# Will this change to a Trainium2 kernel pass its check?

The kernel runs 3 model parts in a row (internvit, dcn, santa) on the 8 cores of one Trainium2 chip. It is written with Tile and Bass and kept as a source tree under src/, which a build step joins into one file. The check builds it, runs it in the instruction-level simulator with the race detector on, and compares the outputs with a reference. The source before the change passes.

## The change

~~~diff
--- a/src/common/consts.py
+++ b/src/common/consts.py
@@ -2,16 +2,19 @@
 from src.common.kinds import ALU, BF16, F32, P
 DIMS = (512, 1024)
 def buffers(first, last):
-    out = [Buf("identity", [P, P], BF16, first, last), Buf("eps", [P, 2], F32, first, last), Buf("ones", [1, P], BF16, first, last)]
+    out = [Buf("identity", [P, P], BF16, first, last), Buf("eps", [P, 2], F32, first, last), Buf("ones", [2, P], BF16, first, last)]
+    out += [Buf("minus_second", [P, 1], F32, first, last)]
     return out + [Buf(f"mean{d}", [P, P], BF16, first, last) for d in DIMS]
 class Consts:
     def __init__(self, nc, sb):
         self.identity, self.eps, self.ones = sb["identity"], sb["eps"], sb["ones"]
+        self.minus_second = sb["minus_second"]
         nc.gpsimd.memset(self.ones[:], 1.0)
         nc.gpsimd.memset(self.identity[:], 0.0)
         nc.gpsimd.affine_select(
             out=self.identity[:], in_=self.identity[:], compare_op=ALU.not_equal, fill=1.0, base=0, pattern=[[-1, P]], channel_multiplier=1
         )
+        nc.vector.tensor_scalar(self.minus_second[:], self.identity[:, 1:2], -1.0, None, ALU.mult)
         nc.vector.memset(self.eps[:, 0:1], 1e-6)
         nc.vector.memset(self.eps[:, 1:2], 1e-5)
         self.mean = {d: sb[f"mean{d}"] for d in DIMS}
--- a/src/common/exchange.py
+++ b/src/common/exchange.py
@@ -1,6 +1,8 @@
 from contextlib import contextmanager
 from src.common.rank import CORES, GROUP
 from src.common.routes import Route, arms
+def pieces(chunks):
+    return range(chunks // 2), range(chunks // 2, chunks)
 class Exchange:
     def __init__(self, tc):
         self.tc, self.cc, self.left = tc, None, None
@@ -26,6 +28,10 @@
         self.cc.wait_inc(sem, inc, acquire=[out])
     def gather(self, out, mine, pattern="R p f -> S p R f"):
         self._broadcast(out, mine, repeat=pattern)
+    def gather_piece(self, out, mine, piece):
+        at = pieces(mine.shape[1])[piece]
+        chunks = slice(at.start, at.stop)
+        self.gather(out[:, :, chunks, :], mine[:, chunks, :], "R p c t -> S p R c t")
     def scatter(self, out, mine, pattern="R p S f -> S p R f"):
         self._broadcast(out, mine, rearrange=pattern)
     def swap(self, landing, mine, slots=False):
--- a/src/common/spread.py
+++ b/src/common/spread.py
@@ -1,7 +1,8 @@
-def split(env, parts, rows):
-    env.nc.vector.tensor_copy(parts[:, 0], rows)
-    env.nc.vector.tensor_sub(parts[:, 1], rows, parts[:, 0])
+from src.common.kinds import ALU
+PARTS = 2
+def split(env, parts, rows, scratch):
+    env.nc.vector.tensor_copy(scratch, rows)
+    env.nc.vector.scalar_tensor_tensor(parts, scratch, env.consts.minus_second[:PARTS], rows, ALU.mult, ALU.add)
 def spread(env, out, parts):
-    for i, part in enumerate(parts):
-        env.nc.tensor.matmul(out, env.consts.ones[:], part, start=i == 0, stop=i == 1)
+    env.nc.tensor.matmul(out, env.consts.ones[:], parts, start=True, stop=True)
 
--- a/src/dcn/first.py
+++ b/src/dcn/first.py
@@ -1,6 +1,6 @@
 from src.common import evac
+from src.common.exchange import pieces
 from src.common.kinds import ALU, ds
-from src.common.matmul import accumulate
 def fold(env, name):
     for i in (0, 1):
         top = env.sb[f"{name}_{i}"]
@@ -17,23 +17,19 @@
     return ap.rearrange("p (q h) t -> p q (h t)", h=2)
 def bias_plus_one(env):
     env.nc.vector.tensor_scalar(env.sb["dcn_bc0p1"][:], env.vectors.cols("dcn_b_c0"), 1.0, None, ALU.add)
-def columns(env, weight, m, ring):
-    nc, sb = env.nc, env.sb
-    ps = ring.next([128, 8, 64])
-    first = accumulate(nc, ps[:], [(env.stream.chunk(weight, c)[:, m * 128 : (m + 1) * 128], sb["dcn_xT"][:, :, c, :]) for c in range(8)])
-    if m == 0:
-        env.order.mark(weight, first)
-    return ps
-def deep(env, ring):
-    for m in (0, 1):
-        ps = columns(env, "dcn_wd1", m, ring)
-        for out in for_both(env, "dcn_hid1", m):
-            evac.relu(env.nc, "act", out, by_pairs(ps[:]), env.vectors.col("dcn_b_d1", m))
-def cross(env, ring):
-    nc, sb = env.nc, env.sb
-    for m in (0, 1):
-        ps = columns(env, "dcn_wc0", m, ring)
-        for out in for_both(env, "dcn_x1", m):
-            bias, own = sb["dcn_bc0p1"][:, m : m + 1], by_pairs(sb["dcn_own"][:, m])
-            nc.vector.scalar_tensor_tensor(out, by_pairs(ps[:]), bias, own, ALU.add, ALU.mult)
+class Columns:
+    def __init__(self, env, weight, m, ring):
+        self.env, self.weight, self.m, self.ps = env, weight, m, ring.next([128, 8, 64])
+    def multiply(self, piece):
+        for c in pieces(8)[piece]:
+            lhsT = self.env.stream.chunk(self.weight, c)[:, self.m * 128 : (self.m + 1) * 128]
+            self.env.nc.tensor.matmul(self.ps[:], lhsT, self.env.sb["dcn_xT"][:, :, c, :], start=c == 0, stop=c == 7)
+def deep(env, group):
+    for out in for_both(env, "dcn_hid1", group.m):
+        evac.relu(env.nc, "act", out, by_pairs(group.ps[:]), env.vectors.col("dcn_b_d1", group.m))
+def cross(env, group):
+    sb, m = env.sb, group.m
+    for out in for_both(env, "dcn_x1", m):
+        bias, own = sb["dcn_bc0p1"][:, m : m + 1], by_pairs(sb["dcn_own"][:, m])
+        env.nc.vector.scalar_tensor_tensor(out, by_pairs(group.ps[:]), bias, own, ALU.add, ALU.mult)
 
--- a/src/dcn/flow.py
+++ b/src/dcn/flow.py
@@ -6,11 +6,15 @@
 from src.santa.config import MINE
 def columns(env):
     ring, sb = env.banks.ring("dcn"), env.sb
+    groups = {w: [first.Columns(env, w, m, ring) for m in (0, 1)] for w in ("dcn_wd1", "dcn_wc0")}
+    for group in groups["dcn_wd1"] + groups["dcn_wc0"]:
+        group.multiply(0)
     first.own_columns(env)
-    first.deep(env, ring)
-    env.exchange.scatter(sb["dcn_hid1r"][:], sb["dcn_hid1"][:])
-    first.cross(env, ring)
-    env.exchange.scatter(sb["dcn_x1r"][:], sb["dcn_x1"][:])
+    for w, empty, name in (("dcn_wd1", first.deep, "hid1"), ("dcn_wc0", first.cross, "x1")):
+        for group in groups[w]:
+            group.multiply(1)
+            empty(env, group)
+        env.exchange.scatter(sb[f"dcn_{name}r"][:], sb[f"dcn_{name}"][:])
     back.finish_second(env)
     y0 = results.FirstHalfOfY0(env)
     for q in (0, 1):
--- a/src/internvit/back.py
+++ b/src/internvit/back.py
@@ -6,23 +6,23 @@
 def first_half(env):
     banks = env.banks.ids("iv_mlp")
     second, up = Project(env, 1, env.banks.ring("iv_second")), mlp.Up(env, 0, banks)
-    up.multiply(0)
-    up.multiply(1)
+    for m in range(4):
+        up.multiply(m, 0)
+    up.multiply(0, 1)
     up.spread(banks[4:6])
-    for m in (0, 1):
-        up.norm(m)
-    for m in (2, 3):
-        up.multiply(m)
+    up.norm(0)
+    for m in (1, 2, 3):
+        up.multiply(m, 1)
         up.norm(m)
     second.project(0)
     second.project(1)
-    second.send()
+    second.x1()
     env.stream.enter("iv_down0", depth=8, after=["iv_xgall1"], upto="sa_wup_7")
-    mlp.down(env, 0, banks[5:] + banks[:1], range(0, 2))
+    mlp.down(env, 0, banks[5:] + banks[:3], range(0, 4))
     second.mean()
-    mlp.down(env, 0, banks[1:3], range(2, 4))
+    mlp.down(env, 0, banks[3:5], range(4, 6))
     second.variance()
-    mlp.down(env, 0, banks[3:5] + banks[:3], range(4, 8))
+    mlp.down(env, 0, (banks[5], banks[0]), range(6, 8), ("dve", "dve"))
     send_part(env, 0)
     second.keep()
 def second_half(env):
@@ -36,7 +36,8 @@
     for m in range(4):
         up.norm(m)
     finish.scale(env, 0, finish.total(env, 0, env.banks.ring("iv_small")))
-    env.exchange.gather(env.sb["dcn_xT"][:], env.sb["iv_yT0"][:], "R p c t -> S p R c t")
+    for piece in (0, 1):
+        env.exchange.gather_piece(env.sb["dcn_xT"][:], env.sb["iv_yT0"][:], piece)
     mlp.down(env, 1, banks)
     send_part(env, 1)
     warm.keep(env, banks[2], 5, env.sb["iv_hid1_0"][:])
--- a/src/internvit/front.py
+++ b/src/internvit/front.py
@@ -5,12 +5,12 @@
     def __init__(self, env, half, ring):
         self.env, self.half, self.ring, self.ps = env, half, ring, []
     def project(self, part):
+        sb, half = self.env.sb, self.half
         self.ps.append(self.ring.next([128, 4, 64]))
-        proj.project(self.env, self.half, self.ps[part], part)
-    def send(self):
-        sb, half = self.env.sb, self.half
-        self.env.exchange.gather(sb[f"iv_xgall{half}"][:], sb[f"iv_xg{half}"][:], "R p c t -> S p R c t")
-        proj.keep(self.env, half, self.ps, "xb", "x1")
+        proj.project(self.env, half, self.ps[part], part)
+        self.env.exchange.gather_piece(sb[f"iv_xgall{half}"][:], sb[f"iv_xg{half}"][:], part)
+    def x1(self):
+        proj.keep(self.env, self.half, self.ps, "xb", "x1")
     def mean(self):
         self.statistics = proj.Statistics(self.env, self.half, self.ring)
         self.statistics.mean()
@@ -70,8 +70,7 @@
         env.stream.enter("iv_attend0", depth=8, after=["iv_mixr0"], upto="dcn_wd3_2")
     else:
         env.stream.enter("iv_up0", depth=8, after=["iv_mixr1"], upto="sa_wup_4")
-def send_first(env, first):
-    first.send()
+def load_behind_first(env):
     env.stream.enter("iv_attend0", depth=8, after=["iv_xgall0"], upto="dcn_wd3_5")
 def attention(env, units, steps, folds):
     first = Project(env, 0, units)
@@ -81,7 +80,7 @@
         17: [lambda: send_mix(env, 0)],
         20: [lambda: proj.residual(env, 0, units)],
         22: [lambda: first.project(0)],
-        23: [lambda: first.project(1), lambda: send_first(env, first)],
+        23: [lambda: first.project(1), first.x1, lambda: load_behind_first(env)],
         25: [first.mean],
         27: [first.variance],
         28: [first.keep, lambda: proj.residual(env, 1, units)],
--- a/src/internvit/mlp.py
+++ b/src/internvit/mlp.py
@@ -1,6 +1,6 @@
 from src.common import evac
 from src.common.kinds import ALU
-from src.common.matmul import accumulate
+from src.common.exchange import pieces
 from src.common.pipeline import Group
 from src.common.spread import spread
 from src.internvit.config import CHUNKS
@@ -11,28 +11,29 @@
     def __init__(self, env, half, banks):
         self.env, self.half = env, half
         self.ps = [env.banks.take(b, [128, 512]) for b in banks[:4]]
-    def multiply(self, m):
-        xg = self.env.sb[f"iv_xgall{self.half}"]
-        cols = slice(m * 128, (m + 1) * 128)
-        accumulate(self.env.nc, self.ps[m][:], [(self.env.stream.chunk("iv_wup", c)[:, cols], xg[:, :, c, :]) for c in range(CHUNKS)])
+    def multiply(self, m, part=None):
+        xg, cols = self.env.sb[f"iv_xgall{self.half}"], slice(m * 128, (m + 1) * 128)
+        for c in range(CHUNKS) if part is None else pieces(CHUNKS)[part]:
+            lhsT = self.env.stream.chunk("iv_wup", c)[:, cols]
+            self.env.nc.tensor.matmul(self.ps[m][:], lhsT, xg[:, :, c, :], start=c == 0, stop=c == CHUNKS - 1)
     def spread(self, banks):
         env = self.env
         for k, (name, bank) in enumerate(zip(("iv_mean", "iv_inv_m"), banks)):
             ps = env.banks.take(bank, [128, 8, 64])
-            spread(env, ps[:], [env.sb[f"iv_stats{self.half}"][:, :, i, k, :] for i in (0, 1)])
+            spread(env, ps[:], env.sb[f"iv_stats{self.half}"][:, :, k, :])
             env.nc.scalar.copy(env.sb[name][:], ps[:].rearrange("p r t -> p (r t)"))
     def norm(self, m):
         sb, pre = self.env.sb, self.env.sb[f"iv_pre{m % 2}"][:]
         self.env.nc.vector.scalar_tensor_tensor(pre, sb["iv_mean"][:], sb["iv_coef"][:, m, 0:1], self.ps[m][:], ALU.mult, ALU.add)
         self.env.nc.vector.tensor_mul(pre, pre, sb["iv_inv_m"][:])
         evac.gelu(self.env, sb[f"iv_hid{self.half}_{m}"][:], pre, sb["iv_coef"][:, m, 1:2])
-def down(env, half, banks, chunks=range(CHUNKS)):
+def down(env, half, banks, chunks=range(CHUNKS), engines=("dve", "act")):
     nc, sb = env.nc, env.sb
     part, groups = sb[f"iv_part{half}"], []
     hid = [sb[f"iv_hid{half}_{k}"][:] for k in range(4)]
     for n in chunks:
         pairs = [(env.stream.chunk("iv_wdown", k)[:, n * 128 : (n + 1) * 128], hid[k]) for k in range(4)]
-        engine, out = "act" if n % 2 else "dve", part[:, :, n, :]
+        engine, out = engines[n % 2], part[:, :, n, :]
         def empty(ps, engine=engine, out=out):
             return evac.copy(nc, engine, out, ps.rearrange("p (s t) -> p s t", t=64))
         groups.append(Group([128, 512], [(ALL, pairs)], engine, empty, part[:]))
--- a/src/internvit/plan.py
+++ b/src/internvit/plan.py
@@ -61,9 +61,9 @@
     out += halves("iv_x1", [128, 8, 64], BF16, proj, normed)
     out += halves("iv_c", [128, 8, 64], BF16, proj, normed)
     out += halves("iv_sq", [128, 8, 64], BF16, proj, normed)
-    out += halves("iv_row", [1, 3, 64], F32, proj, normed)
-    out += halves("iv_parts", [1, 2, 2, 64], BF16, proj, down)
-    out += halves("iv_stats", [1, 8, 2, 2, 64], BF16, ("iv_values", "iv_proj1"), up)
+    out += halves("iv_row", [2, 3, 64], F32, proj, normed)
+    out += halves("iv_parts", [2, 2, 2, 64], BF16, proj, down)
+    out += halves("iv_stats", [2, 8, 2, 64], BF16, ("iv_values", "iv_proj1"), up)
     out += halves("iv_xg", [128, 8, 64], BF16, proj, down)
     out += halves("iv_xgall", [128, 8, 8, 64], BF16, ("iv_values", "iv_proj1"), up)
     for m in range(4):
--- a/src/internvit/proj.py
+++ b/src/internvit/proj.py
@@ -1,7 +1,7 @@
 from src.common.kinds import ALU, BF16, repeat
 from src.common.matmul import accumulate
 from src.common.norms import rstd
-from src.common.spread import split
+from src.common.spread import PARTS, split
 from src.common.tokens import OWN
 from src.common.transpose import turn
 from src.internvit.config import CHUNKS, EPS
@@ -47,8 +47,8 @@
     def variance(self):
         env, sb, half = self.env, self.env.sb, self.half
         self._mean(1, self.sq)
-        env.nc.scalar.copy(self.row[:, 0], self.ps[0:1, 0, :])
-        rstd(env, self.row[:, 1], self.ps[0:1, 1, :], EPS, self.row[:, 2])
-        split(env, self.parts, self.row[:, 0:2])
-        env.exchange.gather(sb[f"iv_stats{half}"][:], self.parts, "R p i k t -> S p R i k t")
+        env.nc.scalar.copy(self.row[:, 0], self.ps[0:PARTS, 0, :])
+        rstd(env, self.row[:, 1], self.ps[0:PARTS, 1, :], EPS, self.row[:, 2])
+        split(env, self.parts[:, 0], self.row[:, 0:2], self.parts[:, 1])
+        env.exchange.gather(sb[f"iv_stats{half}"][:], self.parts[:, 0], "R p k t -> S p R k t")
 
--- a/src/santa/norm.py
+++ b/src/santa/norm.py
@@ -1,6 +1,6 @@
 from src.common import halves
 from src.common.kinds import repeat
-from src.common.spread import split, spread
+from src.common.spread import PARTS, split, spread
 from src.dcn.norm import sides
 from src.santa.config import EPS, HALF, MINE, OWN, PAIR
 def tokens(env, chunks=slice(None)):
@@ -29,7 +29,7 @@
             out = self.squares[:].rearrange("p s t -> p (s t)")
             self.nc.tensor.matmul(out, self.weights, self.sb["sa_sq"][:, m, :], start=m == 0, stop=m == HALF - 1)
         for i, ps in enumerate((self.means, self.squares)):
-            self.nc.scalar.copy(stats[:, i, :], ps[0:1].rearrange("p s t -> p (s t)"))
+            self.nc.scalar.copy(stats[:, i, :], ps[0:PARTS].rearrange("p s t -> p (s t)"))
     def send(self):
         self.env.exchange.gather(self.sb["sa_statsr"][:], self.sb["sa_stats"][:], "R p k t -> S p R k t")
 class Spread:
@@ -39,10 +39,10 @@
     def combine(self):
         mine, other = (self.sb["sa_statsr"][:, h::2].rearrange("p q k t -> p k q t") for h in (0, 1))
         halves.combine(self.env, self.rows[:, 0], self.rows[:, 1], self.sb["sa_scratch"][:], mine, other, EPS)
-        split(self.env, self.parts[:], self.rows[:])
+        split(self.env, self.parts[:, 0], self.rows[:], self.parts[:, 1])
     def spread(self, ring):
         ps = ring.next([128, 2, 4, PAIR])
-        spread(self.env, ps[:].rearrange("p k q t -> p (k q t)"), [self.parts[:, i].rearrange("p k q t -> p (k q t)") for i in (0, 1)])
+        spread(self.env, ps[:].rearrange("p k q t -> p (k q t)"), self.parts[:, 0].rearrange("p k q t -> p (k q t)"))
         self.nc.vector.tensor_copy(self.sb["sa_inv"][:], ps[:, 0])
         self.nc.vector.tensor_copy(self.sb["sa_total"][:], ps[:, 1])
 
--- a/src/santa/plan.py
+++ b/src/santa/plan.py
@@ -15,11 +15,11 @@
         Buf("sa_hall", [128, 8, 8, 50], BF16, "dcn_deep2", "sa_up"),
         Buf("sa_c", [128, 8, 48], BF16, "sa_norm", "sa_norm"),
         Buf("sa_sq", [128, 8, 48], BF16, "sa_norm", "sa_norm"),
-        Buf("sa_stats", [1, 2, 48], F32, "sa_norm", "sa_finish"),
-        Buf("sa_statsr", [1, 8, 2, 48], F32, "dcn_deep2", "sa_up"),
-        Buf("sa_scratch", [1, 2, 4, 48], F32, "sa_norm", "sa_up"),
-        Buf("sa_rows", [1, 2, 4, 48], F32, "sa_norm", "sa_up"),
-        Buf("sa_rows_parts", [1, 2, 2, 4, 48], BF16, "sa_norm", "sa_up"),
+        Buf("sa_stats", [2, 2, 48], F32, "sa_norm", "sa_finish"),
+        Buf("sa_statsr", [2, 8, 2, 48], F32, "dcn_deep2", "sa_up"),
+        Buf("sa_scratch", [2, 2, 4, 48], F32, "sa_norm", "sa_up"),
+        Buf("sa_rows", [2, 2, 4, 48], F32, "sa_norm", "sa_up"),
+        Buf("sa_rows_parts", [2, 2, 2, 4, 48], BF16, "sa_norm", "sa_up"),
         Buf("sa_total", [128, 4, 48], F32, "sa_up", "sa_up"),
         Buf("sa_inv", [128, 4, 48], F32, "sa_up", "sa_up"),
         Buf("sa_coef", [128, 8, 2], F32, "sa_up", "sa_up"),
--- a/src/schedule.py
+++ b/src/schedule.py
@@ -52,12 +52,12 @@
 def layers(env):
     sb, meet = env.sb, env.exchange.open
     units, steps = front.keys_and_values(env)
-    with meet([sb[n][:] for n in ("iv_mixr0", "iv_xgall0", "iv_stats0", "iv_mixr1")], 4, "first"):
+    with meet([sb[n][:] for n in ("iv_mixr0", "iv_xgall0", "iv_stats0", "iv_mixr1")], 5, "first"):
         folds = [lambda: dcn_first.fold(env, "dcn_wd1"), lambda: dcn_first.fold(env, "dcn_wc0"), lambda: dcn_first.bias_plus_one(env)]
         front.attention(env, units, steps, folds)
-    with meet([sb[n][:] for n in ("iv_xgall1", "iv_stats1", "iv_recv0")], 3, "second"):
+    with meet([sb[n][:] for n in ("iv_xgall1", "iv_stats1", "iv_recv0")], 4, "second"):
         back.first_half(env)
-    with meet([sb[n][:] for n in ("dcn_xT", "iv_recv1", "dcn_hid1r", "dcn_x1r")], 4, "third"):
+    with meet([sb[n][:] for n in ("dcn_xT", "iv_recv1", "dcn_hid1r", "dcn_x1r")], 5, "third"):
         back.second_half(env)
         y0 = dcn_flow.columns(env)
     env.order.mark("third left", env.exchange.left)
~~~

## Review

The diff splits gathers into pieces and raises the counts handed to exchange.open from 4, 3, 4 to 5, 4, 5. How does src/common/exchange.py open a meeting, wait, increment and release, and what does _broadcast do with a sliced tile and a sliced destination?

~~~text
$ cat -n src/common/exchange.py | sed -n '1,60p'
1	from contextlib import contextmanager
2	from src.common.rank import CORES, GROUP
3	from src.common.routes import Route, arms
4	class Exchange:
5	    def __init__(self, tc):
6	        self.tc, self.cc, self.left = tc, None, None
7	    @contextmanager
8	    def open(self, landing, transfers, stream):
9	        with self.tc.collective(replica_groups=GROUP, shared_outs=landing, sems=transfers + 1, stream=stream) as self.cc:
10	            self.used, self.sources, self.counted = 0, [], 0
11	            yield
12	            assert self.used == transfers, (self.used, transfers)
13	            if len(self.sources) > self.counted:
14	                self.leave()
15	    def leave(self):
16	        new, self.counted = self.sources[self.counted :], len(self.sources)
17	        inc = len(new) * self.tc.nc.gpsimd.remote_dma_broadcast_local_sem_inc
18	        self.left = self.cc.wait_inc(self.cc.sems[0], inc, acquire_for_writing=new, block_collective=True)
19	    def next_sem(self):
20	        self.used += 1
21	        return self.cc.sems[self.used]
22	    def _broadcast(self, out, mine, **form):
23	        sem = self.next_sem()
24	        inc = self.cc.remote_dma_broadcast_einops(out, mine, remote_sem=sem, local_sem=self.cc.sems[0], **form)
25	        self.sources.append(mine)
26	        self.cc.wait_inc(sem, inc, acquire=[out])
27	    def gather(self, out, mine, pattern="R p f -> S p R f"):
28	        self._broadcast(out, mine, repeat=pattern)
29	    def scatter(self, out, mine, pattern="R p S f -> S p R f"):
30	        self._broadcast(out, mine, rearrange=pattern)
31	    def swap(self, landing, mine, slots=False):
32	        sem = self.next_sem()
33	        for arm, rank in arms(self.tc):
34	            to, out = Route(arm, rank ^ 1), landing[:, rank % 2, :] if slots else landing
35	            self.cc.remote_dma(out, mine, remote_sem=sem, pid=to.pid, routing_id=to.routing_id, dma_engine_mask=to.engines)
36	            self.cc.wait_inc(sem, Route(arm, rank, rank ^ 1).engines.bit_count(), acquire=[landing])
37	    def send_to_zero(self, pieces, whole):
38	        sem = self.next_sem()
39	        for arm, rank in arms(self.tc):
40	            to = Route(arm, 0)
41	            for out, mine in pieces(rank):
42	                self.cc.remote_dma(out, mine, remote_sem=sem, pid=to.pid, routing_id=to.routing_id, dma_engine_mask=to.engines)
43	            if rank == 0:
44	                arrivals = [Route(arm, 0, sender).engines.bit_count() * len(list(pieces(sender))) for sender in range(CORES)]
45	                self.cc.wait_inc(sem, sum(arrivals), acquire=[whole])
~~~

exchange.py hands transfers + 1 to collective and asserts used == transfers; each broadcast takes its own semaphore, so the counts 5, 4, 5 rest on the calls in the meetings. The diff drops order.mark of both dcn weights and changes banks and rings; where are marks, rings, bank ids and stream.enter set or read across src/?

~~~text
$ grep -rnE 'order\.|banks\.(ids|ring|take)|stream\.enter|"iv_second"|"iv_mlp"|"iv_small"|exchange\.(gather|scatter|swap|leave|send)' src
src/internvit/proj.py:53:        env.exchange.gather(sb[f"iv_stats{half}"][:], self.parts, "R p i k t -> S p R i k t")
src/internvit/mlp.py:13:        self.ps = [env.banks.take(b, [128, 512]) for b in banks[:4]]
src/internvit/mlp.py:21:            ps = env.banks.take(bank, [128, 8, 64])
src/internvit/front.py:12:        self.env.exchange.gather(sb[f"iv_xgall{half}"][:], sb[f"iv_xg{half}"][:], "R p c t -> S p R c t")
src/internvit/front.py:25:    turns, mms = env.banks.ring("iv_turned"), env.banks.ring("iv_qkv")
src/internvit/front.py:26:    warm.keep(env, env.banks.ids("iv_warm")[0], 14, env.sb["iv_x1"][:, 0:512])
src/internvit/front.py:28:    units.plain = env.banks.ring("iv_early_scores")
src/internvit/front.py:64:        units.plain = env.banks.ring("iv_scores")
src/internvit/front.py:68:    env.exchange.scatter(sb[f"iv_mixr{half}"][:], sb["iv_mixT"][:, half])
src/internvit/front.py:70:        env.stream.enter("iv_attend0", depth=8, after=["iv_mixr0"], upto="dcn_wd3_2")
src/internvit/front.py:72:        env.stream.enter("iv_up0", depth=8, after=["iv_mixr1"], upto="sa_wup_4")
src/internvit/front.py:75:    env.stream.enter("iv_attend0", depth=8, after=["iv_xgall0"], upto="dcn_wd3_5")
src/internvit/front.py:96:    warm.keep(env, env.banks.ids("iv_warm")[0], 5, env.sb["iv_mixT"][:, 0])
src/internvit/plan.py:11:    "iv_mlp": (0, 1, 2, 3, 4, 5),
src/internvit/plan.py:12:    "iv_small": (6, 7),
src/internvit/plan.py:13:    "iv_second": (6, 7, 4),
src/internvit/scores.py:16:        self.plain, self.shifted, self.mixed = (env.banks.ring(f"iv_{use}") for use in ("scores", "shifted", "mixed"))
src/internvit/back.py:5:    env.exchange.scatter(env.sb[f"iv_recv{half}"][:], env.sb[f"iv_part{half}"][:].rearrange("p s n t -> p s (n t)"))
src/internvit/back.py:7:    banks = env.banks.ids("iv_mlp")
src/internvit/back.py:8:    second, up = Project(env, 1, env.banks.ring("iv_second")), mlp.Up(env, 0, banks)
src/internvit/back.py:20:    env.stream.enter("iv_down0", depth=8, after=["iv_xgall1"], upto="sa_wup_7")
src/internvit/back.py:29:    banks = env.banks.ids("iv_mlp")
src/internvit/back.py:38:    finish.scale(env, 0, finish.total(env, 0, env.banks.ring("iv_small")))
src/internvit/back.py:39:    env.exchange.gather(env.sb["dcn_xT"][:], env.sb["iv_yT0"][:], "R p c t -> S p R c t")
src/internvit/back.py:44:    finish.scale(env, 1, finish.total(env, 1, env.banks.ring("y0_1")))
src/schedule.py:41:    env.stream.enter("load", depth=8, upto="dcn_wc1_15")
src/schedule.py:63:    env.order.mark("third left", env.exchange.left)
src/dcn/first.py:25:        env.order.mark(weight, first)
src/dcn/norm.py:48:        self.env.exchange.swap(sb["dcn_statsr"][:], stats[:])
src/dcn/flow.py:8:    ring, sb = env.banks.ring("dcn"), env.sb
src/dcn/flow.py:11:    env.exchange.scatter(sb["dcn_hid1r"][:], sb["dcn_hid1"][:])
src/dcn/flow.py:13:    env.exchange.scatter(sb["dcn_x1r"][:], sb["dcn_x1"][:])
src/dcn/flow.py:21:    ring, norm = env.banks.ring("dcn"), Norm(env, env.banks.ring("dcn_small"))
src/dcn/flow.py:22:    env.stream.enter("dcn_deep2", depth=8, behind="third left", upto="sa_wdown_3")
src/dcn/rest.py:18:    env.exchange.swap(env.sb["dcn_hid2s"][:], hid2, slots=True)
src/common/warm.py:4:    ps = env.banks.take(bank, [128, 512])
src/common/banks.py:26:        return self.banks.take(bank, shape, dtype)
src/common/stream.py:40:                self.env.order.hold(section, behind)
src/common/pipeline.py:15:        tiles = [self.env.banks.take(b, groups[0].shape) for b in banks[: len(groups)]]
src/results.py:15:        self.env, self.ring, self.turned = env, env.banks.ring("y0_0"), []
(58 lines in all)
~~~

The grep showed iv_mlp as banks 0 to 5 and iv_second as 6, 7, 4 in src/internvit/plan.py, so bank 4 is in both lists, while the diff puts down on banks[3:5] between second.mean and second.variance. What does src/common/banks.py do when a bank with a live tile is taken again?

~~~text
$ cat -n src/common/banks.py | sed -n '1,50p'
1	from src.common.kinds import F32, size_of
2	BANK_BYTES, COUNT = 2048, 8
3	class Banks:
4	    def __init__(self, pool, *plans):
5	        self.pool, self.taken = pool, 0
6	        self.plan = {use: ids for plan in plans for use, ids in plan.items()}
7	        assert len(self.plan) == sum(map(len, plans)), "two uses of one name"
8	        assert all(0 <= i < COUNT for ids in self.plan.values() for i in ids)
9	    def take(self, bank, shape, dtype=F32):
10	        n = size_of(dtype)
11	        for d in shape[1:]:
12	            n *= d
13	        assert n <= BANK_BYTES
14	        self.taken += 1
15	        return self.pool.tile(list(shape), dtype, name=f"bank{bank}_{self.taken}", tag=f"bank{bank}", offset=bank * BANK_BYTES)
16	    def ids(self, use):
17	        return self.plan[use]
18	    def ring(self, use):
19	        return Ring(self, self.plan[use])
20	class Ring:
21	    def __init__(self, banks, ids):
22	        self.banks, self.ids, self.turn = banks, ids, 0
23	    def next(self, shape, dtype=F32):
24	        bank = self.ids[self.turn % len(self.ids)]
25	        self.turn += 1
26	        return self.banks.take(bank, shape, dtype)
~~~

The two lists that share bank 4 were printed as lines 11 and 13 of src/internvit/plan.py, and the diff touches Statistics in src/internvit/proj.py. When does Statistics take its bank, and which instructions read or write that tile from mean to the end of variance?

~~~text
$ cat -n src/internvit/proj.py | sed -n '1,54p'
1	from src.common.kinds import ALU, BF16, repeat
2	from src.common.matmul import accumulate
3	from src.common.norms import rstd
4	from src.common.spread import split
5	from src.common.tokens import OWN
6	from src.common.transpose import turn
7	from src.internvit.config import CHUNKS, EPS
8	def scaled_biases(env):
9	    nc, sb, vec = env.nc, env.sb, env.vectors
10	    nc.vector.tensor_mul(sb["iv_lsb_a"][:], vec.cols("internvit_ls_a"), vec.cols("internvit_b_o"))
11	    nc.vector.tensor_mul(sb["iv_lsb_m"][:], vec.cols("internvit_ls_m"), vec.cols("internvit_b_down"))
12	    nc.vector.tensor_mul(sb["iv_lsg"][:], vec.cols("internvit_ls_a"), vec.cols("internvit_g_m"))
13	def residual(env, half, ring):
14	    nc, sb = env.nc, env.sb
15	    ps = ring.next([128, CHUNKS, OWN], BF16)
16	    for c in range(CHUNKS):
17	        turn(env, ps[:, c, :], sb["iv_own"][:, half, c * 128 : (c + 1) * 128])
18	    xb = sb[f"iv_xb{half}"][:]
19	    nc.vector.tensor_add(xb, ps[:], repeat(sb["iv_lsb_a"][:], 2, OWN))
20	    nc.vector.tensor_mul(sb[f"iv_xbg{half}"][:], xb, env.vectors.spread("internvit_g_m", OWN))
21	    nc.vector.tensor_add(sb[f"iv_xbb{half}"][:], xb, repeat(sb["iv_lsb_m"][:], 2, OWN))
22	def project(env, half, ps, part):
23	    chunks = range(part * CHUNKS // 2, (part + 1) * CHUNKS // 2)
24	    for m in chunks:
25	        pairs = [(env.stream.chunk("iv_wo", r)[:, m * 128 : (m + 1) * 128], env.sb[f"iv_mixr{half}"][:, r, :]) for r in range(8)]
26	        accumulate(env.nc, ps[:, m - chunks.start, :], pairs)
27	    add_scaled(env, env.sb["iv_lsg"][:], ps, env.sb[f"iv_xbg{half}"], env.sb[f"iv_xg{half}"], chunks)
28	def keep(env, half, parts, x, out):
29	    n = CHUNKS // 2
30	    for i, ps in enumerate(parts):
31	        add_scaled(env, env.vectors.cols("internvit_ls_a"), ps, env.sb[f"iv_{x}{half}"], env.sb[f"iv_{out}{half}"], range(i * n, (i + 1) * n))
32	def add_scaled(env, gain, ps, x, out, chunks):
33	    for i, m in enumerate(chunks):
34	        env.nc.vector.scalar_tensor_tensor(out[:, m, :], ps[:, i, :], gain[:, m : m + 1], x[:, m, :], ALU.mult, ALU.add)
35	class Statistics:
36	    def __init__(self, env, half, ring):
37	        self.env, self.half, self.ps = env, half, ring.next([128, 2, OWN])
38	        self.x1, self.c, self.sq, self.row, self.parts = (env.sb[f"iv_{n}{half}"][:] for n in ("x1", "c", "sq", "row", "parts"))
39	        self.weights = env.consts.mean[CHUNKS * 128][:]
40	    def _mean(self, i, x):
41	        for c in range(CHUNKS):
42	            self.env.nc.tensor.matmul(self.ps[:, i, :], self.weights, x[:, c, :], start=c == 0, stop=c == CHUNKS - 1)
43	    def mean(self):
44	        self._mean(0, self.x1)
45	        self.env.nc.vector.tensor_sub(self.c, self.x1, repeat(self.ps[:, 0, :], 1, CHUNKS))
46	        self.env.nc.vector.tensor_mul(self.sq, self.c, self.c)
47	    def variance(self):
48	        env, sb, half = self.env, self.env.sb, self.half
49	        self._mean(1, self.sq)
50	        env.nc.scalar.copy(self.row[:, 0], self.ps[0:1, 0, :])
51	        rstd(env, self.row[:, 1], self.ps[0:1, 1, :], EPS, self.row[:, 2])
52	        split(env, self.parts, self.row[:, 0:2])
53	        env.exchange.gather(sb[f"iv_stats{half}"][:], self.parts, "R p i k t -> S p R i k t")
~~~

banks.py makes a fixed-offset tile per tag with no check of a live one; Statistics takes one tile at creation (proj.py line 37) and variance still reads and writes it (lines 49 to 51). Project's mean creates it per the diff context. How does src/common/pipeline.py take and fill banks[3:5], including bank 4, and in what order?

~~~text
$ cat -n src/common/pipeline.py | sed -n '1,45p'
1	class Group:
2	    def __init__(self, shape, parts, engine, evacuate, out, cook=None, cooked=()):
3	        self.shape, self.parts, self.engine, self.evacuate, self.out = shape, parts, engine, evacuate, out
4	        self.cook, self.cooked = cook, cooked
5	class Pipeline:
6	    def __init__(self, env):
7	        self.env = env
8	        self.made = env.tc.alloc_semaphore("groups_made")
9	        self.cooked = env.tc.alloc_semaphore("groups_cooked")
10	        self.empty = {e: env.tc.alloc_semaphore(f"groups_emptied_{e}") for e in ("act", "dve")}
11	    def run(self, name, groups, banks, reads, act_reads=(), dve_reads=()):
12	        nc, made, empty, done = self.env.nc, self.made, self.empty, {}
13	        engines = {"act": nc.scalar, "dve": nc.vector}
14	        counts, last, cooked = {"act": 0, "dve": 0}, [], 0
15	        tiles = [self.env.banks.take(b, groups[0].shape) for b in banks[: len(groups)]]
16	        with self.env.tc.tile_critical(name=name, done=done):
17	            for i, g in enumerate(groups):
18	                ps = tiles[i % len(tiles)]
19	                if i >= len(tiles):
20	                    nc.tensor.wait_ge(*last[i - len(tiles)])
21	                mixed = len({str(view) for view, _ in g.parts}) < len(g.parts)
22	                for n, (view, pairs) in enumerate(g.parts):
23	                    for j, (lhsT, rhs) in enumerate(pairs):
24	                        start = j == 0 and not (mixed and n)
25	                        mm = nc.tensor.matmul(ps[view], lhsT, rhs, start=start, stop=j == len(pairs) - 1, skip_group_check=mixed)
26	                mm.then_inc(made, 1)
27	                engines["dve" if g.cook else g.engine].wait_ge(made, i + 1)
28	                counts[g.engine] += 1
29	                if g.cook:
30	                    counts["dve"] += 1
31	                    cooked += 2
32	                    start, off, end = g.cook
33	                    start(ps[:]).then_inc(self.cooked, 1)
34	                    nc.vector.wait_ge(self.cooked, cooked - 1)
35	                    off(ps[:]).then_inc(empty["dve"], 1)
36	                    nc.vector.wait_ge(empty["dve"], counts["dve"])
37	                    end(ps[:]).then_inc(self.cooked, 1)
38	                    nc.scalar.wait_ge(self.cooked, cooked)
39	                    last.append((empty["dve"], counts["dve"]))
40	                else:
41	                    last.append((empty[g.engine], counts[g.engine]))
42	                g.evacuate(ps[:]).then_inc(empty[g.engine], 1)
43	                done.setdefault((empty[g.engine], counts[g.engine]), []).extend([g.out, *g.cooked])
44	            done.setdefault((made, len(groups)), []).extend(reads)
45	            if cooked:
~~~

Two live tiles of tag bank4 would overlap in program order, the Statistics tile from proj.py line 37 and a down tile. What do the Tile pages say happens when a tile of the same tag and offset is allocated while the earlier one still has later accesses?

~~~text
$ grep -rnE 'releas|deadlock|same tag|overlap' docs
(library or docs, not printed)
~~~

pipeline.py line 15 takes both tiles before the critical section, and line 25 fills them. The grep pointed to lines 48 and 50 of docs/trainium-docs/programming-models/02-tile.md on hand-placed tiles. Does a tile's first write wait for all users of the earlier overlapping tile, and what becomes of accesses to the earlier tile that come later?

~~~text
$ cat -n docs/trainium-docs/programming-models/02-tile.md | sed -n '24,72p'
(library or docs, not printed)
~~~

02-tile.md line 33 says that tiles of one tag share slots, and line 48 that Tile holds back the first write of a tile placed with offset= until the last use of every tile written before it on the same bytes. In lib/concourse, how does Tile decide an earlier tile's last use, and does its scheduler keep program order?

~~~text
$ grep -rnE 'last use|last_use|def (release|tile_release|_release|manual_schedule|tile_critical|wait_inc)|Deadlock detected|program order|release.*(tag|slot)' lib/concourse
(library or docs, not printed)
~~~

The grep pointed to tile_scheduler.py lines 131 to 145, where a deadlock message names slot waits, and to tile_rust.pyi line 667; neither printed how last use is settled. Does src/ force an instruction order, who reads the dropped dcn marks, how many banks has the dcn ring, and how are pools opened?

~~~text
$ grep -rnE 'manual_schedule|priority|psum_pool|tile_pool|sbuf_pool|def (hold|mark)|behind|dcn_small|"dcn":|TileContext|add_dep|reorder|order = |Order\(|self\.marks' src
src/schedule.py:27:        pool = stack.enter_context(tc.tile_pool(name="arena", bufs=1))
src/schedule.py:28:        psum = stack.enter_context(tc.tile_pool(name="banks", bufs=1, space=PSUM))
src/schedule.py:35:        stack.enter_context(tc.manual_schedule(engines={ENG.PE, ENG.Activation, ENG.DVE, ENG.Pool, ENG.SP}))
src/dcn/flow.py:21:    ring, norm = env.banks.ring("dcn"), Norm(env, env.banks.ring("dcn_small"))
src/dcn/flow.py:22:    env.stream.enter("dcn_deep2", depth=8, behind="third left", upto="sa_wdown_3")
src/dcn/plan.py:3:BANKS = {"dcn": (0, 1, 2, 3, 4, 5), "dcn_small": (6, 7), "y1": (3,)}
src/common/stream.py:30:    def enter(self, stage, depth=1, behind=None, after=(), upto=None):
src/common/stream.py:35:            self.issue([(self.env.sb[name][:], src) for name, src in now], depth, behind, [self.env.sb[n][:] for n in after], f"stream_{now[0][0]}")
src/common/stream.py:36:    def issue(self, loads, depth, behind, after, name):
src/common/stream.py:39:            if behind:
src/common/stream.py:40:                self.env.order.hold(section, behind)
src/common/order.py:5:        self.tc, self.marks = tc, {}
src/common/order.py:6:    def mark(self, name, inst):
src/common/order.py:7:        self.marks[name] = inst.ins
src/common/order.py:8:    def hold(self, inst, name):
src/common/order.py:9:        self.tc.add_manual_dep(inst, self.marks[name].name, SYNC, reason=f"held behind {name}")
src/common/env.py:15:        self.order = Order(tc)
~~~

src/schedule.py line 35 puts PE, Activation, DVE, Pool and SP under manual_schedule, pools have bufs=1 (lines 27, 28), dcn has six banks for four column tiles, and hold was printed with "third left" as its key. Does manual_schedule, at tile_rust.pyi line 667 from the earlier grep, keep program order across a slot wait?

~~~text
$ cat -n lib/concourse/tile_rust.pyi | sed -n '664,724p'
(library or docs, not printed)
~~~

The stub at lines 667 to 669 gave only the signature of manual_schedule and did not show whether order is kept. What do the Tile pages say of manual_schedule and of an instruction that waits for a slot whose last user stands later in program order?

~~~text
$ grep -rnE 'manual_schedule|Deadlock detected|slot wait|waits for a slot|later in program' docs/trainium-docs/programming-models
(library or docs, not printed)
~~~

Lines 184 and 206 of 02-tile.md settle it: inside the region each listed engine issues as written, and the compile stops with a deadlock where the slot that one instruction needs is freed by nothing but an instruction written later on the same engine. In src/internvit/front.py, does Project draw only two tiles from its ring before mean, so that Statistics gets bank 4, and does variance use that same object?

~~~text
$ cat -n src/internvit/front.py | sed -n '1,24p'
1	from src.common import warm
2	from src.internvit import fold, norm_in, proj, qkv, weights
3	from src.internvit.scores import TICKS, Attention
4	class Project:
5	    def __init__(self, env, half, ring):
6	        self.env, self.half, self.ring, self.ps = env, half, ring, []
7	    def project(self, part):
8	        self.ps.append(self.ring.next([128, 4, 64]))
9	        proj.project(self.env, self.half, self.ps[part], part)
10	    def send(self):
11	        sb, half = self.env.sb, self.half
12	        self.env.exchange.gather(sb[f"iv_xgall{half}"][:], sb[f"iv_xg{half}"][:], "R p c t -> S p R c t")
13	        proj.keep(self.env, half, self.ps, "xb", "x1")
14	    def mean(self):
15	        self.statistics = proj.Statistics(self.env, self.half, self.ring)
16	        self.statistics.mean()
17	    def variance(self):
18	        self.statistics.variance()
19	    def keep(self):
20	        proj.keep(self.env, self.half, self.ps, "xbb", "xbb")
21	def vectors(env, ring):
22	    for page in (0, 1):
23	        env.vectors.turn(page, ring)
24	def keys_and_values(env):
~~~

Front.py lines 8 and 15 to 18 confirmed it: the two project tiles take banks 6 and 7, Statistics takes bank 4, and variance uses that same object. What does the check of the changed kernel report, now that down on banks[3:5] stands between second.mean and second.variance in back.py?

## Verdict

1. The change moves banks in first_half: down for chunks 4 and 5 now takes banks[3:5] between second.mean and second.variance.
2. iv_mlp is 0 to 5 and iv_second is 6, 7, 4 (plan.py 11, 13). Project draws 6 and 7, then Statistics draws 4 (front.py 8, 15; proj.py 37).
3. Before, that place held banks[1:3], so bank 4 stayed with Statistics; down reached it after variance. Now pipeline.py 15 takes banks 3 and 4 and line 25 writes chunk 5 into bank 4.
4. variance still writes the Statistics tile on PE and reads it on ACT and in rstd (proj.py 49 to 51). Tile makes the down write wait for that last use (02-tile.md 48).
5. schedule.py 35 fixes the written order on PE, so the variance matmuls stand behind the down section that waits for them. 02-tile.md 206 names a near case, a slot freed by nothing but a later instruction of the same engine, as a compile stop with a deadlock; here the last reads of the tile wait for those later matmuls. This risk weighs most and fires.
6. Closed: four dcn tiles fit the six banks (dcn/plan.py 3); each broadcast takes its own semaphore (exchange.py 19 to 26); the printed hold key is "third left" (flow.py 22).
7. Open, weighed lighter: SBUF placement of the two-partition tiles, the stream's chunk order, and acquire on a slice of a landing tile.

Forecast: deadlock.

## The check

~~~text
tile_stack_internvit_dcn_santa.py: 52 modules, 1681 lines
E   concourse.bass_interp.DeadlockException: Deadlock detected!
E   Tile sa_wdown_1_1827 (needed by I-9576, InstRemoteWaitInc from src/common/stream.py:38) is waiting for a slot of tag 'sa_wdown_1' (without tag= or offset=, a tile's tag is its name) of pool 'arena' (bufs=1); live tiles on the bytes of that tag's free slots: iv_inv_m_1281, iv_pre0_1283.
E   Tile bank4_111_1466 (needed by I-9509, InstRemoteWaitInc from src/common/pipeline.py:16) is waiting for a slot of tag 'bank4' of pool 'banks' (bufs=1); all of that tag's slots are held by bank4_109_1450.
E   If the tiles on a line above must be live at the same time, raise bufs= for their tag or give some of them another tag.
E   If tiles on the same bytes must be live at the same time, give one of them other bytes, for example with offset= or a larger ring window.
Core 0 deadlocked waiting for tile slot sa_wdown_1_1827 (space=SB, bytes=524288, tag=Some("sa_wdown_1_arena_95")) in I-9576
Core 0 deadlocked waiting for tile slot bank4_111_1466 (space=PSUM, bytes=262144, tag=Some("bank4_banks_98")) in I-9509
(cores stuck: [0]; every core's waits and its program are in check.log)
1 failed
~~~

## Finding the cause

The output showed bank4_111 waiting for bank4_109, as forecast, and a second wait of sa_wdown_1 on iv_inv_m and iv_pre0 whose cause it did not show. In src/internvit/back.py, which banks do the down sections and tiles of first_half hold around mean and variance?

~~~text
$ cat -n src/internvit/back.py | sed -n '1,50p'
1	from src.common import warm
2	from src.internvit import finish, mlp
3	from src.internvit.front import Project
4	def send_part(env, half):
5	    env.exchange.scatter(env.sb[f"iv_recv{half}"][:], env.sb[f"iv_part{half}"][:].rearrange("p s n t -> p s (n t)"))
6	def first_half(env):
7	    banks = env.banks.ids("iv_mlp")
8	    second, up = Project(env, 1, env.banks.ring("iv_second")), mlp.Up(env, 0, banks)
9	    for m in range(4):
10	        up.multiply(m, 0)
11	    up.multiply(0, 1)
12	    up.spread(banks[4:6])
13	    up.norm(0)
14	    for m in (1, 2, 3):
15	        up.multiply(m, 1)
16	        up.norm(m)
17	    second.project(0)
18	    second.project(1)
19	    second.x1()
20	    env.stream.enter("iv_down0", depth=8, after=["iv_xgall1"], upto="sa_wup_7")
21	    mlp.down(env, 0, banks[5:] + banks[:3], range(0, 4))
22	    second.mean()
23	    mlp.down(env, 0, banks[3:5], range(4, 6))
24	    second.variance()
25	    mlp.down(env, 0, (banks[5], banks[0]), range(6, 8), ("dve", "dve"))
26	    send_part(env, 0)
27	    second.keep()
28	def second_half(env):
29	    banks = env.banks.ids("iv_mlp")
30	    up = mlp.Up(env, 1, banks[1:])
31	    up.multiply(0)
32	    up.multiply(1)
33	    up.spread((banks[5], banks[0]))
34	    up.multiply(2)
35	    up.multiply(3)
36	    for m in range(4):
37	        up.norm(m)
38	    finish.scale(env, 0, finish.total(env, 0, env.banks.ring("iv_small")))
39	    for piece in (0, 1):
40	        env.exchange.gather_piece(env.sb["dcn_xT"][:], env.sb["iv_yT0"][:], piece)
41	    mlp.down(env, 1, banks)
42	    send_part(env, 1)
43	    warm.keep(env, banks[2], 5, env.sb["iv_hid1_0"][:])
44	def finish_second(env):
45	    finish.scale(env, 1, finish.total(env, 1, env.banks.ring("y0_1")))
~~~

Back.py shows Up on banks 0 to 3, spread on 4 and 5, the first down section on 5, 0, 1, 2, Statistics on 4 between lines 22 and 24, and down on 3 and 4 inside it. How does the end of src/common/pipeline.py close a section, so that a bank of the first section can be taken again?

~~~text
$ cat -n src/common/pipeline.py | sed -n '42,70p'
42	                g.evacuate(ps[:]).then_inc(empty[g.engine], 1)
43	                done.setdefault((empty[g.engine], counts[g.engine]), []).extend([g.out, *g.cooked])
44	            done.setdefault((made, len(groups)), []).extend(reads)
45	            if cooked:
46	                done.setdefault((self.cooked, cooked), []).extend(dve_reads)
47	            for i, t in enumerate(tiles):
48	                done.setdefault(last[range(i, len(groups), len(tiles))[-1]], []).append(t[:])
49	            done.get((empty["act"], counts["act"]), []).extend(act_reads)
~~~

Pipeline.run takes reads, act_reads and dve_reads (pipeline.py line 11), and the diff changed down in src/internvit/mlp.py for the engines argument. What reads, act_reads and dve_reads does down hand over, and do they depend on which engines empty the banks?

~~~text
$ cat -n src/internvit/mlp.py | sed -n '1,45p'
1	from src.common import evac
2	from src.common.kinds import ALU
3	from src.common.exchange import pieces
4	from src.common.pipeline import Group
5	from src.common.spread import spread
6	from src.internvit.config import CHUNKS
7	ALL = slice(None)
8	def weights(env, name):
9	    return [env.sb[f"{name}_{i}"][:] for i in range(4)]
10	class Up:
11	    def __init__(self, env, half, banks):
12	        self.env, self.half = env, half
13	        self.ps = [env.banks.take(b, [128, 512]) for b in banks[:4]]
14	    def multiply(self, m, part=None):
15	        xg, cols = self.env.sb[f"iv_xgall{self.half}"], slice(m * 128, (m + 1) * 128)
16	        for c in range(CHUNKS) if part is None else pieces(CHUNKS)[part]:
17	            lhsT = self.env.stream.chunk("iv_wup", c)[:, cols]
18	            self.env.nc.tensor.matmul(self.ps[m][:], lhsT, xg[:, :, c, :], start=c == 0, stop=c == CHUNKS - 1)
19	    def spread(self, banks):
20	        env = self.env
21	        for k, (name, bank) in enumerate(zip(("iv_mean", "iv_inv_m"), banks)):
22	            ps = env.banks.take(bank, [128, 8, 64])
23	            spread(env, ps[:], env.sb[f"iv_stats{self.half}"][:, :, k, :])
24	            env.nc.scalar.copy(env.sb[name][:], ps[:].rearrange("p r t -> p (r t)"))
25	    def norm(self, m):
26	        sb, pre = self.env.sb, self.env.sb[f"iv_pre{m % 2}"][:]
27	        self.env.nc.vector.scalar_tensor_tensor(pre, sb["iv_mean"][:], sb["iv_coef"][:, m, 0:1], self.ps[m][:], ALU.mult, ALU.add)
28	        self.env.nc.vector.tensor_mul(pre, pre, sb["iv_inv_m"][:])
29	        evac.gelu(self.env, sb[f"iv_hid{self.half}_{m}"][:], pre, sb["iv_coef"][:, m, 1:2])
30	def down(env, half, banks, chunks=range(CHUNKS), engines=("dve", "act")):
31	    nc, sb = env.nc, env.sb
32	    part, groups = sb[f"iv_part{half}"], []
33	    hid = [sb[f"iv_hid{half}_{k}"][:] for k in range(4)]
34	    for n in chunks:
35	        pairs = [(env.stream.chunk("iv_wdown", k)[:, n * 128 : (n + 1) * 128], hid[k]) for k in range(4)]
36	        engine, out = engines[n % 2], part[:, :, n, :]
37	        def empty(ps, engine=engine, out=out):
38	            return evac.copy(nc, engine, out, ps.rearrange("p (s t) -> p s t", t=64))
39	        groups.append(Group([128, 512], [(ALL, pairs)], engine, empty, part[:]))
40	    env.pipeline.run(f"iv_down{half}_{chunks.start}", groups, banks, weights(env, "iv_wdown") + hid)
~~~

The pipeline closes each bank with its last emptying count (lines 47 to 48) and down passes no engine reads, so any emptied bank may be retaken. What does check.log say of bank4_109, bank4_111, sa_wdown_1, iv_inv_m and iv_pre0, and is the second wait independent of the first?

~~~text
$ grep -rnE 'bank4_1|sa_wdown_1|iv_inv_m|iv_pre0|released by|release of|I-95(09|76)|waiting (for|to)' check.log
2:Core 0, ins I-9510, InstRemoteWaitInc from src/common/pipeline.py:16 deadlocked waiting for instruction I-9509, InstRemoteWaitInc from src/common/pipeline.py:16 to start in instruction I-9510
3:Core 0, ins I-9511, InstRemoteWaitInc from src/common/pipeline.py:16 deadlocked waiting for instruction I-9510, InstRemoteWaitInc from src/common/pipeline.py:16 to start in instruction I-9511
4:Core 0, ins I-9512, InstRemoteWaitInc from src/common/pipeline.py:16 deadlocked waiting for instruction I-9511, InstRemoteWaitInc from src/common/pipeline.py:16 to start in instruction I-9512
5:Core 0, ins I-9513, InstRemoteWaitInc from src/common/pipeline.py:16 deadlocked waiting for instruction I-9512, InstRemoteWaitInc from src/common/pipeline.py:16 to start in instruction I-9513
6:Core 0, ins I-9514, InstRemoteWaitInc from src/common/pipeline.py:16 deadlocked waiting for instruction I-9513, InstRemoteWaitInc from src/common/pipeline.py:16 to start in instruction I-9514
7:Core 0, ins I-9515, InstRemoteWaitInc from src/common/pipeline.py:16 deadlocked waiting for instruction I-9514, InstRemoteWaitInc from src/common/pipeline.py:16 to start in instruction I-9515
8:Core 0, ins I-9516, InstRemoteWaitInc from src/common/pipeline.py:16 deadlocked waiting for instruction I-9515, InstRemoteWaitInc from src/common/pipeline.py:16 to start in instruction I-9516
9:Core 0, ins I-9517, InstRemoteWaitInc from src/common/pipeline.py:16 deadlocked waiting for instruction I-9516, InstRemoteWaitInc from src/common/pipeline.py:16 to start in instruction I-9517
10:Core 0, ins I-9518, InstNoOp from src/common/pipeline.py:16 deadlocked waiting for instruction I-9515, InstRemoteWaitInc from src/common/pipeline.py:16 to start in instruction I-9518
11:Core 0, ins I-9518, InstNoOp from src/common/pipeline.py:16 deadlocked waiting for instruction I-9512, InstRemoteWaitInc from src/common/pipeline.py:16 to start in instruction I-9518
12:Core 0, ins I-9518, InstNoOp from src/common/pipeline.py:16 deadlocked waiting for instruction I-9509, InstRemoteWaitInc from src/common/pipeline.py:16 to start in instruction I-9518
13:Core 0, ins I-9518, InstNoOp from src/common/pipeline.py:16 deadlocked waiting for instruction I-9517, InstRemoteWaitInc from src/common/pipeline.py:16 to start in instruction I-9518
14:Core 0, ins I-9518, InstNoOp from src/common/pipeline.py:16 deadlocked waiting for instruction I-9514, InstRemoteWaitInc from src/common/pipeline.py:16 to start in instruction I-9518
15:Core 0, ins I-9518, InstNoOp from src/common/pipeline.py:16 deadlocked waiting for instruction I-9511, InstRemoteWaitInc from src/common/pipeline.py:16 to start in instruction I-9518
16:Core 0, ins I-9518, InstNoOp from src/common/pipeline.py:16 deadlocked waiting for instruction I-9516, InstRemoteWaitInc from src/common/pipeline.py:16 to start in instruction I-9518
[cut]
~~~

The printed lines of check.log are instructions from pipeline.py line 16 that wait for others, back to I-9509, to start, and I-9509 is the one that the check's message shows waiting for bank4_111; those lines did not show whether the sa_wdown_1 wait is independent, but it likely follows from it. Does the kernel pass once chunk 5 uses bank 1, which the section for chunks 0 to 3 has emptied?

The message names bank4_111 (pipeline.py line 16), which waits for the slot held by bank4_109. In back.py line 22, second.mean creates Statistics, which draws bank 4 as the third bank of iv_second (6, 7, 4). Line 23, changed from banks[1:3] to banks[3:5], then asks for banks 3 and 4. The Statistics tile keeps bank 4 until the copy and rstd in second.variance on line 24, whose PE matmuls are written after that down section. manual_schedule (schedule.py line 35) keeps this order on PE, so the section waits for the tile and the tile's last use waits for the section. The wait of sa_wdown_1 on iv_inv_m and iv_pre0 is likely a consequence further down. Bank 1 held chunk 2 of the first down section and is free by then.

~~~diff
--- a/src/internvit/back.py
+++ b/src/internvit/back.py
@@ -20,7 +20,7 @@
     env.stream.enter("iv_down0", depth=8, after=["iv_xgall1"], upto="sa_wup_7")
     mlp.down(env, 0, banks[5:] + banks[:3], range(0, 4))
     second.mean()
-    mlp.down(env, 0, banks[3:5], range(4, 6))
+    mlp.down(env, 0, (banks[3], banks[1]), range(4, 6))
     second.variance()
     mlp.down(env, 0, (banks[5], banks[0]), range(6, 8), ("dve", "dve"))
     send_part(env, 0)
~~~

The build gets past both slot waits, since no bank of iv_mlp taken between mean and variance is held by a later user, and the check likely passes. The likeliest remaining failure is one hidden behind the deadlock, in the two-row statistics or the gathers by pieces.

~~~text
tile_stack_internvit_dcn_santa.py: 52 modules, 1681 lines
Relative error of output 0 in the simulator: 2.886e-03
Relative error of output 1 in the simulator: 4.900e-03
Relative error of output 2 in the simulator: 5.467e-03
1 passed
~~~

## Why

In src/internvit/back.py, second.mean creates Statistics, whose PSUM tile takes the third bank of ring iv_second (6, 7, 4), bank 4. The change put the down section for chunks 4 and 5 on banks 3 and 4, between second.mean and second.variance. The variance matmuls still write the Statistics tile and stand behind that section on PE, which src/schedule.py lists in manual_schedule. Tile's scheduler stopped the build: bank4_111 waited for the slot held by bank4_109, by the numbering in banks.py the Statistics tile. Moving chunk 5 to bank 1 was the sole edit, and the check passed. The wait of sa_wdown_1 also went; its link was not traced.

Between mean and variance, a down section failed on banks 3 and 4 while Statistics held bank 4; banks 1 and 2 before the change, and 3 and 1 after the edit, passed.

Read before the verdict: src/common/exchange.py:1-60, src/common/banks.py:1-50, src/internvit/proj.py:1-54, src/common/pipeline.py:1-45, docs/trainium-docs/programming-models/02-tile.md:24-72, lib/concourse/tile_rust.pyi:664-724, src/internvit/front.py:1-24.
